# Will this change to a Trainium2 kernel pass its check?

The kernel runs 3 model parts in a row (whispe, codegen350, persimmon) on the 8 cores of one Trainium2 chip. It is written with Tile and Bass and kept as a source tree under src/, which a build step joins into one file. The check builds it, runs it in the instruction-level simulator with the race detector on, and compares the outputs with a reference. The source before the change passes.

## The change

~~~diff
--- a/src/common/consts.py
+++ b/src/common/consts.py
@@ -52,11 +52,13 @@
         rest = (np.arange(P) % HEAD >= ROT).astype(np.float32)[:, None]
         table = nc.inline_tensor(np.concatenate([PARTS[n]() for n in REST] + [rest], axis=1), name="const_table")
         raw, self.tile, self.rest = kit.sb("consts.raw"), kit.sb("consts"), kit.sb("rest")
-        kit.stream.fetch(raw, [(raw[:], table[:, :])], nc.scalar)
-        nc.gpsimd.tensor_copy(self.tile[:], raw[:, :WIDE])
-        nc.gpsimd.tensor_copy(self.rest[:], raw[:, WIDE:])
+        kit.stream.fetch(raw, [(raw[:], table[:, :])], nc.sync)
+        self.raw = raw
         at = 0
         for name, n in REST.items():
             setattr(self, name, self.tile[:, at : at + n])
             at += n
+    def cast_rest(self, kit):
+        kit.nc.gpsimd.tensor_copy(self.tile[:], self.raw[:, :WIDE])
+        kit.nc.gpsimd.tensor_copy(self.rest[:], self.raw[:, WIDE:])
 
--- a/src/common/exchange.py
+++ b/src/common/exchange.py
@@ -1,4 +1,5 @@
 from src.common.dims import GROUPS
+from src.common.order import wait_for
 class Channel:
     def __init__(self, kit, outs, sems, stream=None):
         self.kit = kit
@@ -9,12 +10,14 @@
         return self
     def __exit__(self, *args):
         return self.guard.__exit__(*args)
-    def _send(self, dst, src, **how):
+    def _send(self, dst, src, gate=None, **how):
         sem = self.free.pop(0)
         inc = self.cc.remote_dma_broadcast_einops(dst, src, remote_sem=sem, **how)
+        if gate is not None:
+            wait_for(self.kit, self.cc.last_trigger, gate, "the DMA engines are another exchange's")
         return self.cc.wait_inc(sem, inc, acquire=[dst])
-    def gather(self, dst, src, pattern):
-        return self._send(dst, src, repeat=pattern)
+    def gather(self, dst, src, pattern, gate=None):
+        return self._send(dst, src, gate, repeat=pattern)
     def swap(self, dst, src, pattern):
         return self._send(dst, src, rearrange=pattern)
 def gather(kit, dst, src, pattern, stream=None):
--- a/src/common/norms.py
+++ b/src/common/norms.py
@@ -8,8 +8,21 @@
     nc.vector.bn_aggr(mv[lo:hi, 0:2], raw[lo:hi])
     nc.vector.tensor_scalar(col(2), col(1), EPS, None, ALU.add)
     nc.vector.tensor_scalar(col(3), col(0), -1.0, None, ALU.mult)
-    nc.gpsimd.tensor_tensor(col(4), col(2), kit.consts.power[lo:hi, :], ALU.pow)
-    nc.gpsimd.tensor_tensor(col(5), col(3), col(4), ALU.mult)
+    return root(kit, mv, lo, hi)
+def stats_act(kit, name, x, junk, lo, hi):
+    nc = kit.nc
+    mv, n = kit.sb(name + ".mv"), x.shape[1]
+    col = lambda i: mv[lo:hi, i : i + 1]
+    nc.scalar.activation(junk, x, ACTF.Identity, accum_out=col(0))
+    nc.gpsimd.tensor_scalar(col(3), col(0), -1.0 / n, None, ALU.mult)
+    nc.scalar.activation(junk, x, ACTF.Square, bias=col(3), accum_out=col(1))
+    nc.gpsimd.tensor_scalar(col(2), col(1), 1.0 / n, EPS, ALU.mult, ALU.add)
+    nc.gpsimd.tensor_scalar(col(0), col(3), -1.0, None, ALU.mult)
+    return root(kit, mv, lo, hi)
+def root(kit, mv, lo, hi):
+    col = lambda i: mv[lo:hi, i : i + 1]
+    kit.nc.gpsimd.tensor_tensor(col(4), col(2), kit.consts.power[lo:hi, :], ALU.pow)
+    kit.nc.gpsimd.tensor_tensor(col(5), col(3), col(4), ALU.mult)
     return col(0), col(4), col(5)
 def halves(x):
     return [x[:, c : c + COLS] for c in range(0, x.shape[1], COLS)]
--- a/src/common/vecs.py
+++ b/src/common/vecs.py
@@ -1,27 +1,26 @@
 from src.common.arena import Buf
 from src.common.dims import BF16, F32, P
-def bufs(first, last):
-    return [Buf("rows", (P, P), BF16, first, first), Buf("cols", (P, P), F32, first, last), Buf("cols16", (P, P), BF16, first, last)]
+def bufs(group, first, last):
+    return [Buf(f"{group}.rows", (P, P), BF16, first, first), Buf(f"{group}.cols", (P, P), F32, first, last), Buf(f"{group}.cols16", (P, P), BF16, first, last)]
 class Vecs:
-    def __init__(self, kit, names):
-        self.kit, self.at, n = kit, {}, 0
+    def __init__(self, kit, group, names):
+        self.kit, self.group, self.at, self.n = kit, group, {}, 0
         for name in names:
             count = kit.ins[name].shape[0] // P
-            self.at[name] = (n, count)
-            n += count
-        assert n <= P
-        self.n = n
-    def load(self):
-        self.rows = self.kit.sb("rows")
+            self.at[name] = (self.n, count)
+            self.n += count
+        assert self.n <= P
+    def load(self, queue):
+        self.rows = self.kit.sb(f"{self.group}.rows")
         pairs = []
         for name, (at, count) in self.at.items():
             pairs.append((self.rows[at : at + count, :], self.kit.ins[name].rearrange("(r c) -> r c", c=P)))
-        self.kit.stream.fetch(self.rows, pairs, self.kit.nc.scalar)
-    def turn(self, eye, bank):
+        self.kit.stream.fetch(self.rows, pairs, queue)
+    def turn(self, bank):
         nc, n = self.kit.nc, self.n
         ps = self.kit.ps("vecs.turn", [bank], (P, P), dtype=BF16)
-        nc.tensor.transpose(ps[:, :n], self.rows[:n, :], eye[:n, :n])
-        self.cols, self.cols16 = self.kit.sb("cols"), self.kit.sb("cols16")
+        nc.tensor.transpose(ps[:, :n], self.rows[:n, :], self.kit.consts.eye[:n, :n])
+        self.cols, self.cols16 = self.kit.sb(f"{self.group}.cols"), self.kit.sb(f"{self.group}.cols16")
         nc.vector.tensor_copy(self.cols[:, :n], ps[:, :n])
         nc.vector.tensor_copy(self.cols16[:, :n], ps[:, :n])
     def col(self, name, k=0):
@@ -34,4 +33,13 @@
     def col16(self, name, k=0):
         at, _ = self.at[name]
         return self.cols16[:, at + k : at + k + 1]
+class Groups:
+    def __init__(self, groups):
+        self.home = {name: g for g in groups for name in g.at}
+    def col(self, name, k=0):
+        return self.home[name].col(name, k)
+    def span(self, name):
+        return self.home[name].span(name)
+    def col16(self, name, k=0):
+        return self.home[name].col16(name, k)
 
--- a/src/persimmon/enter.py
+++ b/src/persimmon/enter.py
@@ -4,11 +4,6 @@
 from src.common.norms import center, center_act, stats
 from src.persimmon.config import IN
 FLIP = (6, 7)
-def load(kit):
-    live = kit.live
-    live.y1 = kit.sb("y1")
-    kit.nc.gpsimd.memset(live.y1[0:OWN, WIDTH:IN], 0.0)
-    kit.nc.sync.dma_start(out=live.y1[2 * OWN : 2 * OWN + 1, :], in_=kit.ins["persimmon_b_down"].rearrange("(o c) -> o c", o=1))
 def run(kit):
     nc, live = kit.nc, kit.live
     lo, hi = OWN, 2 * OWN
--- a/src/schedule.py
+++ b/src/schedule.py
@@ -1,4 +1,5 @@
 from contextlib import ExitStack
+from concourse import mybir
 from src.codegen350 import angles, plan as plan2
 from src.codegen350 import attend as attend2, config as config2, down as down2, enter as enter2, finish as finish2, qkv as qkv2, up as up2
 from src.common import consts, softmax, stream, vecs
@@ -7,12 +8,13 @@
 from src.common.exchange import Channel
 from src.common.kit import Kit
 from src.persimmon import config as config3, down as down3, enter as enter3, finish as finish3, merge, plan as plan3, up as up3
-from src.whispe import attend, config, ffn, finish, norm_a, out_proj, plan, qkv
+from src.whispe import attend, begin, config, ffn, finish, out_proj, plan
 STAGES = plan.STAGES + plan2.STAGES + plan3.STAGES
 FIRST, LAST = STAGES[0], STAGES[-1]
 SHARED = [
     *consts.bufs(FIRST, LAST),
-    *vecs.bufs(FIRST, LAST),
+    *vecs.bufs("vecs1", FIRST, plan.FFN),
+    *vecs.bufs("vecs2", FIRST, LAST),
     Buf("y0", (config.ROWS + 1, WIDTH), BF16, FIRST, plan2.FINISH),
     Buf("y0all", (config.ROWS, CORES, WIDTH), BF16, plan2.ENTER, plan2.DOWN),
     Buf("y1", (config2.ROWS + 1, config3.IN), BF16, FIRST, LAST),
@@ -28,33 +30,23 @@
         second(kit)
         third(kit)
 def first(kit):
-    ins = kit.ins
-    kit.consts = consts.Consts(kit)
-    norm_a.load(kit)
-    kit.vecs = vecs.Vecs(kit, config.COLUMNS + config2.COLUMNS + config3.COLUMNS)
-    kit.vecs.load()
-    kit.stream.pump(1)
-    kit.consts.load_rest(kit)
-    kit.live.b_v = kit.sb("whispe.b_v")
-    kit.nc.scalar.dma_start(out=kit.live.b_v[:], in_=ins["whispe_b_v"][:].partition_broadcast(128))
-    softmax.prepare(kit, "whispe", kit.nc.gpsimd.memset)
-    kit.stream.pump(4)
-    kit.vecs.turn(kit.consts.eye, 0)
-    for part in range(2):
-        norm_a.run(kit, part)
-        qkv.run(kit, part)
-    out_proj.load(kit)
-    finish.load(kit)
-    enter3.load(kit)
-    kit.stream.pump(5)
+    tc, engines = kit.tc, mybir.EngineType
+    groups = [vecs.Vecs(kit, "vecs1", config.COLUMNS), vecs.Vecs(kit, "vecs2", config2.COLUMNS + config3.COLUMNS)]
+    kit.vecs = vecs.Groups(groups)
+    with tc.manual_schedule(engines={engines.SP, engines.PE, engines.Activation, engines.DVE, engines.Pool}):
+        kit.consts = consts.Consts(kit)
+        begin.loads(kit, *groups)
+        begin.run(kit, groups[0])
+        kit.consts.cast_rest(kit)
+        groups[1].turn(0)
     attend.run(kit)
+    angles.load(kit)
     out_proj.residual(kit)
     out_proj.run(kit)
     kit.stream.pump(9, gate=kit.live.gate1)
-    angles.load(kit)
     out_proj.keep(kit)
+    angles.run(kit, (2, 3))
     ffn.run(kit)
-    angles.run(kit, (2, 3))
     kit.stream.pump(3)
 def second(kit):
     live = kit.live
@@ -62,9 +54,9 @@
     live.mix, live.hid, live.got = kit.sb("codegen350.mix"), kit.sb("codegen350.hid"), {}
     enter2.run(kit)
     finish.run(kit)
-    finish.store(kit)
     qkv2.turned(kit, qkv2.K, (0, 1))
     kit.stream.pump(8, gate=live.gate2)
+    finish.store(kit, live.gate2)
     qkv2.turned(kit, qkv2.Q, (1,))
     qkv2.values(kit)
     attend2.scores(kit, 1)
--- /dev/null
+++ b/src/whispe/begin.py
@@ -0,0 +1,35 @@
+from src.common import softmax
+from src.whispe import norm_a, out_proj, qkv
+from src.whispe.config import BLOCKS, TILES
+def loads(kit, first, rest):
+    nc = kit.nc
+    norm_a.load(kit)
+    first.load(nc.sync)
+    kit.stream.pump(1)
+    b_v = kit.live.b_v = kit.sb("whispe.b_v")
+    kit.stream.fetch(b_v, [(b_v[:], kit.ins["whispe_b_v"][:].partition_broadcast(128))], nc.sync)
+    kit.consts.load_rest(kit)
+    rest.load(nc.sync)
+    kit.stream.pump(2)
+    out_proj.load(kit)
+    kit.stream.pump(7)
+def run(kit, first):
+    nc = kit.nc
+    softmax.prepare(kit, "whispe", nc.vector.memset)
+    cols, banks = {}, {}
+    for t in range(TILES + 1):
+        if t < TILES:
+            cols[t] = norm_a.sums(kit, t)
+        if t == 1:
+            first.turn(0)
+        if t > 0:
+            j = (t - 1) // norm_a.PER
+            if (t - 1) % norm_a.PER == 0:
+                banks[j] = norm_a.banks_of(kit, j)
+            norm_a.flip(kit, t - 1, cols[t - 1], banks[j])
+        if t > 1 and t % norm_a.PER == 0:
+            norm_a.put(kit, j, banks[j])
+        if t > 2 and t % norm_a.PER == 1:
+            qkv.run(kit, j - 1)
+    qkv.run(kit, BLOCKS - 1)
+
--- a/src/whispe/config.py
+++ b/src/whispe/config.py
@@ -4,7 +4,6 @@
 BLOCKS = TOKENS // BLOCK
 ROWS = BLOCKS * OWN
 TILES = TOKENS // P
-PART = 3 * P
 HIDDEN = 4096
 CHUNK = 512
 CHUNKS = HIDDEN // CHUNK
--- a/src/whispe/finish.py
+++ b/src/whispe/finish.py
@@ -1,16 +1,14 @@
 from src.common.dims import BLOCK, COLS, CORES, OWN
-from src.common.exchange import gather
+from src.common.exchange import Channel
 from src.whispe.config import BLOCKS, ROWS
-def load(kit):
-    kit.live.y0 = kit.sb("y0")
-    kit.nc.sync.dma_start(out=kit.live.y0[ROWS : ROWS + 1, :], in_=kit.ins["codegen350_b_down"].rearrange("(o c) -> o c", o=1))
 def run(kit):
     nc, live = kit.nc, kit.live
     nc.scalar.copy(live.y0[:ROWS, :COLS], live.down[0][:])
     nc.vector.tensor_copy(live.y0[:ROWS, COLS:], live.down[1][:])
-def store(kit):
+def store(kit, gate):
     every = kit.sb("y0all")
-    gather(kit, every[:], kit.live.y0[:ROWS, :], "R p c -> S p R c", stream="out")
+    with Channel(kit, [every[:]], 1, stream="out") as channel:
+        channel.gather(every[:], kit.live.y0[:ROWS, :], "R p c -> S p R c", gate)
     out = kit.outs[0]
     for j in range(BLOCKS):
         rows = out[j * BLOCK : (j + 1) * BLOCK, :].rearrange("(r i) c -> i r c", r=CORES)
--- a/src/whispe/norm_a.py
+++ b/src/whispe/norm_a.py
@@ -1,29 +1,33 @@
-from src.common.dims import ACTF, ALU, BF16, KT, P
-from src.common.norms import center, halves, stats
-from src.whispe.config import PART, TILES
-PER = PART // P
+from src.common.dims import ACTF, ALU, BF16, BLOCK, KT, P
+from src.common.norms import center, center_act, halves, stats, stats_act
+from src.whispe.config import TILES
+PER = BLOCK // P
+BANKS = ((4, 5), (6, 7))
+ON_ACT = (1, 3)
 def load(kit):
     x, nc = kit.ins["whispe_x"], kit.nc
-    kit.live.x = []
-    for t in range(TILES):
-        tile = kit.sb("whispe.x")
+    kit.live.x = [kit.sb("whispe.x") for _ in range(TILES)]
+    for t, tile in enumerate(kit.live.x):
         kit.stream.fetch(tile, [(tile[:], x[t * P : (t + 1) * P, :])], nc.scalar if t % 2 else nc.sync)
-        kit.live.x.append(tile)
     kit.live.h = kit.sb("whispe.h")
-def run(kit, part):
+def sums(kit, t):
+    x = kit.live.x[t]
+    if t in ON_ACT:
+        return stats_act(kit, "whispe.ln", x[:], kit.sb("whispe.n")[:], 0, P)
+    return stats(kit, "whispe.ln", halves(x[:]), 0, P)
+def flip(kit, t, cols, banks):
+    nc, n = kit.nc, kit.sb("whispe.n")
+    (center_act if t in ON_ACT else center)(kit, n[:], kit.live.x[t][:], cols)
+    for k in range(KT):
+        nc.tensor.transpose(banks[k // 4][:, k % 4, t % PER * P : (t % PER + 1) * P], n[:, k * P : (k + 1) * P], kit.consts.eye)
+def banks_of(kit, j):
+    return [kit.ps("whispe.turn", [b], (P, 4, BLOCK), dtype=BF16) for b in BANKS[j % 2]]
+def put(kit, j, banks):
     nc, live = kit.nc, kit.live
-    pair = [kit.ps("whispe.turn", [4 + b], (P, 2, PART), dtype=BF16) for b in range(KT // 2)]
-    for i in range(PER):
-        t = part * PER + i
-        cols = stats(kit, "whispe.ln", halves(live.x[t][:]), 0, P)
-        n = kit.sb("whispe.n")
-        center(kit, n[:], live.x[t][:], cols)
-        for k in range(KT):
-            nc.tensor.transpose(pair[k // 2][:, k % 2, i * P : (i + 1) * P], n[:, k * P : (k + 1) * P], kit.consts.eye)
     for k in range(KT):
-        out, src = live.h[:, k, part * PART : (part + 1) * PART], pair[k // 2][:, k % 2, :]
+        out, src = live.h[:, k, j * BLOCK : (j + 1) * BLOCK], banks[k // 4][:, k % 4, :]
         g, b = kit.vecs.col("whispe_g_a", k), kit.vecs.col("whispe_b_a", k)
-        if k // 2 == 3:
+        if k // 4:
             nc.vector.tensor_scalar(out, src, g, b, ALU.mult, ALU.add)
         else:
             nc.scalar.activation(out, src, ACTF.Identity, bias=b, scale=g)
--- a/src/whispe/out_proj.py
+++ b/src/whispe/out_proj.py
@@ -7,11 +7,15 @@
 def load(kit):
     nc, live = kit.nc, kit.live
     live.xo, live.hi, live.lo = kit.sb("whispe.xo"), kit.sb("whispe.hi"), kit.sb("whispe.lo")
+    live.y0, live.y1 = kit.sb("y0"), kit.sb("y1")
     pid = nc.sync.partition_id()
-    for j in range(BLOCKS):
-        nc.sync.dma_start(out=live.xo[j * OWN : (j + 1) * OWN, :], in_=kit.ins["whispe_x"][bass.ds(pid * OWN + j * BLOCK, OWN), :])
-    for tile, name in ((live.xo, "whispe_b_o"), (live.hi, "whispe_b_down")):
-        nc.sync.dma_start(out=tile[ROWS : ROWS + 1, :], in_=kit.ins[name].rearrange("(o c) -> o c", o=1))
+    row = lambda name: kit.ins[name].rearrange("(o c) -> o c", o=1)
+    pairs = [(live.xo[j * OWN : (j + 1) * OWN, :], kit.ins["whispe_x"][bass.ds(pid * OWN + j * BLOCK, OWN), :]) for j in range(BLOCKS)]
+    kit.stream.fetch(live.xo, pairs + [(live.xo[ROWS : ROWS + 1, :], row("whispe_b_o"))], nc.sync)
+    kit.stream.fetch(live.hi, [(live.hi[ROWS : ROWS + 1, :], row("whispe_b_down"))], nc.sync)
+    kit.stream.fetch(live.y0, [(live.y0[ROWS : ROWS + 1, :], row("codegen350_b_down"))], nc.sync)
+    kit.stream.fetch(live.y1, [(live.y1[2 * OWN : 2 * OWN + 1, :], row("persimmon_b_down"))], nc.sync)
+    nc.vector.memset(live.y1[0:OWN, WIDTH:], 0.0)
 def residual(kit):
     nc, live = kit.nc, kit.live
     live.out = [kit.ps("whispe.o", [b], (ROWS, COLS)) for b in OUT]
--- a/src/whispe/plan.py
+++ b/src/whispe/plan.py
@@ -6,7 +6,7 @@
 NORM, QKV, ATTEND, OUT, FFN, FINISH = STAGES
 BUFS = [
     Buf("whispe.x", (P, WIDTH), BF16, NORM, NORM, TILES),
-    Buf("whispe.n", (P, WIDTH), BF16, NORM, NORM, 3),
+    Buf("whispe.n", (P, WIDTH), BF16, NORM, NORM, 4),
     Buf("whispe.ln.raw", (P, 2, 6), F32, NORM, NORM, TILES),
     Buf("whispe.ln.mv", (P, 6), F32, NORM, NORM, TILES),
     Buf("whispe.h", (P, KT, TOKENS), BF16, NORM, QKV),
--- a/src/whispe/qkv.py
+++ b/src/whispe/qkv.py
@@ -1,24 +1,20 @@
-from src.common.dims import ACTF, ALU, HEAD, KT, P
+from src.common.dims import ACTF, ALU, BLOCK, HEAD, KT, P
 from src.common.softmax import ROWS
-from src.whispe.config import PART, TOKENS
 BANKS = (0, 1, 2, 3)
-def run(kit, part):
+def run(kit, j):
     nc, live = kit.nc, kit.live
     w = kit.stream.get("whispe.qkv")
     weight = lambda i, k: w[:, (i * KT + k) * P : (i * KT + k + 1) * P]
-    span = slice(part * PART, (part + 1) * PART)
+    span = slice(j * BLOCK, (j + 1) * BLOCK)
     for i, (dst, bias) in enumerate(((live.q, "whispe_b_q"), (live.k, "whispe_b_k"))):
-        ps = kit.ps("whispe.proj", BANKS, (P, PART))
+        ps = kit.ps("whispe.proj", BANKS, (P, BLOCK))
         for k in range(KT):
             nc.tensor.matmul(ps[:], lhsT=weight(i, k), rhs=live.h[:, k, span], start=k == 0, stop=k == KT - 1)
         col = kit.vecs.col(bias)
-        for h, (lo, hi) in enumerate(ROWS):
-            if i == 0:
-                nc.scalar.activation(dst[h][lo:hi, span], ps[lo:hi, :], ACTF.Identity, bias=col[lo:hi, :])
-            else:
-                nc.vector.tensor_scalar(dst[h][lo:hi, span], ps[lo:hi, :], col[lo:hi, :], None, ALU.add)
-    for i in range(PART // P):
-        t = part * (PART // P) + i
+        (alo, ahi), (blo, bhi) = ROWS
+        nc.scalar.activation(dst[0][alo:ahi, span], ps[alo:ahi, :], ACTF.Identity, bias=col[alo:ahi, :])
+        nc.vector.tensor_scalar(dst[1][blo:bhi, span], ps[blo:bhi, :], col[blo:bhi, :], None, ALU.add)
+    for t in range(BLOCK // P * j, BLOCK // P * (j + 1)):
         ps = kit.ps("whispe.proj", BANKS, (P, 2, HEAD))
         for k in range(KT):
             nc.tensor.matmul(ps[:], lhsT=live.h[:, k, t * P : (t + 1) * P], rhs=weight(2, k), start=k == 0, stop=k == KT - 1)
~~~

## Review

The change moves loads to nc.sync, adds a gate to finish.store and wraps the start in manual_schedule. How does src/common/stream.py order its fetches, and what does pump with a gate wait for?

~~~text
$ cat -n src/common/stream.py | sed -n '1,46p'
1	from dataclasses import dataclass
2	from src.common.arena import Buf
3	from src.common.dims import BF16, P
4	from src.common.order import wait_for
5	SLOT = 4096
6	SLOTS = 16
7	SEMS = 12
8	TICKS = 16
9	@dataclass
10	class Load:
11	    name: str
12	    last: str
13	    views: list
14	def bufs(loads, first):
15	    return [Buf(f"ring{s}", (P, SLOT), BF16, first, loads[s::SLOTS][-1].last) for s in range(SLOTS)]
16	class Stream:
17	    def __init__(self, kit, loads):
18	        self.kit, self.slots, self.loads, self.next, self.ring = kit, {}, loads, 0, 0
19	        self.sems = [kit.tc.alloc_semaphore(f"stream{i}") for i in range(SEMS)]
20	    def fetch(self, tile, pairs, queue, gate=None):
21	        sem = self.sems[self.ring % SEMS]
22	        self.ring += 1
23	        with self.kit.tc.tile_critical(name="fetch", done={(sem, TICKS * len(pairs)): [tile[:]]}) as section:
24	            for out, view in pairs:
25	                queue.dma_start(out=out, in_=view).then_inc(sem, TICKS)
26	        if gate is not None:
27	            wait_for(self.kit, section, gate, "the exchange has the DMA engines")
28	    def pump(self, count, gate=None):
29	        for load in self.loads[self.next : self.next + count]:
30	            slot, at, pairs = self.kit.arena.take(f"ring{self.next % SLOTS}"), 0, []
31	            for view in load.views:
32	                n = 1
33	                for x in view.shape[1:]:
34	                    n *= x
35	                dst = slot[:, at : at + n]
36	                if len(view.shape) == 3:
37	                    dst = dst.rearrange("p (a b) -> p a b", a=view.shape[1])
38	                pairs.append((dst, view))
39	                at += n
40	            assert at <= SLOT, load.name
41	            self.fetch(slot, pairs, self.kit.nc.sync, gate)
42	            gate = None
43	            self.slots[load.name] = slot
44	            self.next += 1
45	    def get(self, name):
46	        return self.slots[name]
~~~

Stream.fetch takes sems[ring % 12] with 16 per pair and no order of its own between fetches on one semaphore. Where does src/common/arena.py place each Buf, and does it refuse an overlap of live tiles?

~~~text
$ cat -n src/common/arena.py | sed -n '1,56p'
1	from dataclasses import dataclass
2	from math import prod
3	from src.common.dims import BANK, BF16, F32
4	LIMIT = 204 * 1024
5	@dataclass(frozen=True)
6	class Buf:
7	    name: str
8	    shape: tuple
9	    dtype: object
10	    first: str
11	    last: str
12	    count: int = 1
13	    @property
14	    def bytes(self):
15	        size = prod(self.shape[1:]) * (2 if self.dtype is BF16 else 4)
16	        return -(-size // 32) * 32
17	def plan(bufs, stages):
18	    at = {s: i for i, s in enumerate(stages)}
19	    slots = [(b, i) for b in bufs for i in range(b.count)]
20	    slots.sort(key=lambda x: (-(at[x[0].last] - at[x[0].first] + 1) * x[0].bytes, x[0].name, x[1]))
21	    placed, out = [], {}
22	    for b, i in slots:
23	        lo, hi = at[b.first], at[b.last]
24	        assert lo <= hi, b
25	        taken = sorted((o, o + n) for o, n, l, h in placed if l <= hi and lo <= h)
26	        off = 0
27	        for s, e in taken:
28	            if off + b.bytes <= s:
29	                break
30	            off = max(off, e)
31	        placed.append((off, b.bytes, lo, hi))
32	        out[b.name, i] = off
33	    top = max(o + n for o, n, _, _ in placed)
34	    assert top <= LIMIT, f"the plan needs {top} bytes per partition"
35	    return out
36	class Arena:
37	    def __init__(self, tc, bufs, stages):
38	        self.bufs = {b.name: b for b in bufs}
39	        assert len(self.bufs) == len(bufs)
40	        self.offsets = plan(bufs, stages)
41	        self.turn = {}
42	        self.tc = tc
43	    def open(self, stack):
44	        self.sbuf = stack.enter_context(self.tc.sbuf_pool(name="arena", bufs=1))
45	        self.psum = stack.enter_context(self.tc.psum_pool(name="banks", bufs=1))
46	        return self
47	    def take(self, name):
48	        b = self.bufs[name]
49	        n = self.turn[name] = self.turn.get(name, -1) + 1
50	        return self.sbuf.tile(list(b.shape), b.dtype, name=f"{name}_{n}".replace(".", "_"), offset=self.offsets[name, n % b.count])
51	    def bank(self, name, index, shape, dtype=F32):
52	        n = self.turn[name] = self.turn.get(name, -1) + 1
53	        return self.psum.tile(list(shape), dtype, name=f"{name}_{n}".replace(".", "_"), offset=index * BANK)
54	    def turn_of(self, name, banks, shape, dtype=F32):
55	        n = self.turn.get(name, -1) + 1
56	        return self.bank(name, banks[n % len(banks)], shape, dtype)
~~~

arena.plan places by stage and the tile is taken at that offset. The critical section with its done counts is used in src/common/stream.py line 23, and begin is put under manual_schedule by the change. Which pages of docs/ define the two?

~~~text
$ grep -rnE 'manual_schedule|tile_critical|done=|alloc_semaphore' docs
(library or docs, not printed)
~~~

The page programming-models/02-tile.md treats critical sections, their semaphores and manual order. Which tiles does src/codegen350/angles.py take in load and run, now that both stand earlier, and which constants do they read?

~~~text
$ cat -n src/codegen350/angles.py | sed -n '1,22p'
1	from src.codegen350.config import TILES, TOKENS
2	from src.common.consts import ROT
3	from src.common.dims import ACTF, BF16, P
4	N = ROT // 2
5	def load(kit):
6	    kit.live.angles = kit.sb("codegen350.angles")
7	    for i, name in enumerate(("cos", "sin")):
8	        kit.nc.sync.dma_start(out=kit.live.angles[:, i], in_=kit.ins["codegen350_" + name].rearrange("(a p) i -> p a i", p=P))
9	def run(kit, banks):
10	    nc, live = kit.nc, kit.live
11	    flat = kit.sb("codegen350.turned")
12	    for i, name in enumerate(("cos", "sin")):
13	        ps = kit.ps("codegen350.turn", banks[:1], (N, TOKENS), dtype=BF16)
14	        for a in range(TILES):
15	            nc.tensor.transpose(ps[:, a * P : (a + 1) * P], live.angles[:, i, a, :], kit.consts.eye)
16	        nc.vector.tensor_copy(flat[:, i, :], ps[:])
17	        wide = kit.ps("codegen350.spread", banks[1:], (P, TOKENS))
18	        nc.tensor.matmul(wide[:], lhsT=kit.consts.spread[:N, :], rhs=flat[:, i, :], start=True, stop=True)
19	        out = kit.sb("codegen350." + name)
20	        bias = kit.consts.rest[:] if name == "cos" else 0.0
21	        nc.scalar.activation(out[:], wide[:], ACTF.Identity, bias=bias)
22	        setattr(live, name, out)
~~~

In which stages does src/codegen350/plan.py let the angle buffers and codegen350 tiles live?

~~~text
$ cat -n src/codegen350/plan.py | sed -n '1,31p'
1	from src.codegen350.config import BLOCKS, HT, ROWS, TILES, TOKENS
2	from src.common.arena import Buf
3	from src.common.consts import ROT
4	from src.common.dims import BF16, BLOCK, CORES, F32, KT, P, WIDTH
5	from src.common.heads import PITCH
6	STAGES = ["codegen350.enter", "codegen350.qkv", "codegen350.attend", "codegen350.up", "codegen350.down", "codegen350.finish"]
7	ENTER, QKV, ATTEND, UP, DOWN, FINISH = STAGES
8	BUFS = [
9	    Buf("codegen350.ln.raw", (ROWS, 2, 6), F32, ENTER, ENTER),
10	    Buf("codegen350.ln.mv", (ROWS, 6), F32, ENTER, ENTER),
11	    Buf("codegen350.n", (ROWS, WIDTH), BF16, ENTER, ENTER),
12	    Buf("codegen350.own", (P, KT, ROWS), BF16, ENTER, QKV),
13	    Buf("codegen350.h", (P, CORES, KT, ROWS), BF16, ENTER, DOWN),
14	    Buf("codegen350.angles", (P, 2, TILES, ROT // 2), BF16, ENTER, ENTER),
15	    Buf("codegen350.turned", (ROT // 2, 2, TOKENS), BF16, ENTER, ENTER),
16	    Buf("codegen350.cos", (P, TOKENS), BF16, ENTER, DOWN),
17	    Buf("codegen350.sin", (P, TOKENS), BF16, ENTER, DOWN),
18	    Buf("codegen350.byc", (P, TOKENS), BF16, QKV, DOWN, 2),
19	    Buf("codegen350.bys", (P, TOKENS), BF16, QKV, DOWN, 2),
20	    Buf("codegen350.flat", (P, TOKENS), BF16, QKV, QKV),
21	    *[Buf(f"codegen350.{x}{h}", (P, TOKENS), BF16, ENTER, DOWN) for x in "qk" for h in range(2)],
22	    Buf("codegen350.v", (P, TILES, 2, PITCH), BF16, ENTER, DOWN),
23	    Buf("codegen350.neg", (P, 2), BF16, ATTEND, DOWN, 4),
24	    Buf("codegen350.p", (P, 2, BLOCK), BF16, ATTEND, DOWN, 6),
25	    Buf("codegen350.rec", (P, 2, 1), F32, ATTEND, DOWN, 4),
26	    Buf("codegen350.rows", (P, 2, P), BF16, ATTEND, DOWN, 2),
27	    Buf("codegen350.mix", (P, BLOCKS, BLOCK), BF16, ATTEND, DOWN),
28	    Buf("codegen350.hid", (P, HT, BLOCKS, BLOCK), BF16, UP, DOWN),
29	    Buf("codegen350.part", (P, 2, WIDTH), BF16, DOWN, FINISH, 2),
30	    Buf("codegen350.got", (P, 2, WIDTH), BF16, DOWN, FINISH, 2),
31	]
~~~

Which banks, tiles and constants does src/whispe/ffn.py use after angles.run has been moved in front of it?

~~~text
$ cat -n src/whispe/ffn.py | sed -n '1,36p'
1	from src.common.dims import ACTF, COLS, KT, P, WIDTH
2	from src.whispe.config import CHUNK, CHUNKS, ROWS
3	UP, DOWN = (4, 5), (6, 7)
4	PER = CHUNK // P
5	def up(kit, c):
6	    nc, live = kit.nc, kit.live
7	    w = kit.stream.get(f"whispe.up{c}").rearrange("p (k c) -> p k c", c=CHUNK)
8	    ps, hid = kit.ps("whispe.up", UP, (P, PER, ROWS)), kit.sb("whispe.hid")
9	    for m in range(PER):
10	        for k in range(KT):
11	            nc.tensor.matmul(ps[:, m, :], lhsT=w[:, k, m * P : (m + 1) * P], rhs=live.h2[:, k, :], start=k == 0, stop=k == KT - 1)
12	        nc.scalar.activation(hid[:, m, :], ps[:, m, :], ACTF.Gelu_apprx_tanh, bias=kit.vecs.col("whispe_b_up", c * PER + m))
13	    return hid
14	def down(kit, c, hid):
15	    nc, live = kit.nc, kit.live
16	    w = kit.stream.get(f"whispe.down{c}").rearrange("p (k c) -> p k c", c=WIDTH)
17	    for n, ps in enumerate(live.down):
18	        for m in range(PER):
19	            last = c == CHUNKS - 1 and m == PER - 1
20	            rhs = w[:, m, n * COLS : (n + 1) * COLS]
21	            nc.tensor.matmul(ps[:], lhsT=hid[:, m, :], rhs=rhs, start=False, stop=last, skip_group_check=True)
22	def residual(kit):
23	    nc, live = kit.nc, kit.live
24	    live.down = [kit.ps("whispe.down", [b], (ROWS, COLS)) for b in DOWN]
25	    for n, ps in enumerate(live.down):
26	        cols = slice(n * COLS, (n + 1) * COLS)
27	        nc.tensor.matmul(ps[:], lhsT=kit.consts.pick3[: ROWS + 1, :], rhs=live.hi[: ROWS + 1, cols], start=True, stop=False, skip_group_check=True)
28	        nc.tensor.matmul(ps[:], lhsT=kit.consts.eye[:ROWS, :ROWS], rhs=live.lo[:, cols], start=False, stop=False, skip_group_check=True)
29	def run(kit):
30	    before = up(kit, 0)
31	    residual(kit)
32	    for c in range(1, CHUNKS):
33	        hid = up(kit, c)
34	        down(kit, c - 1, before)
35	        before = hid
36	    down(kit, CHUNKS - 1, before)
~~~

Open hazard: angles (ENTER) is taken before out_proj, and cos, sin, turned before ffn, so bytes may be shared with whispe tiles. Which sizes do the constants of src/common have?

~~~text
$ grep -rnE '^[A-Z][A-Z0-9_, ]* = ' src/common
src/common/arena.py:4:LIMIT = 204 * 1024
src/common/dims.py:2:P = 128
src/common/dims.py:3:CORES = 8
src/common/dims.py:4:GROUPS = [list(range(CORES))]
src/common/dims.py:5:BLOCK = 256
src/common/dims.py:6:OWN = BLOCK // CORES
src/common/dims.py:7:HALF = OWN // 2
src/common/dims.py:8:WIDTH = 1024
src/common/dims.py:9:KT = WIDTH // P
src/common/dims.py:10:HEAD = 64
src/common/dims.py:11:COLS = 512
src/common/dims.py:12:BANK = 2048
src/common/dims.py:13:EPS = 1e-05
src/common/dims.py:14:BF16 = mybir.dt.bfloat16
src/common/dims.py:15:F32 = mybir.dt.float32
src/common/dims.py:16:ACTF = mybir.ActivationFunctionType
src/common/dims.py:17:ALU = mybir.AluOpType
src/common/dims.py:18:AXES = ("core_a", "core_b", "hbm")
src/common/stream.py:5:SLOT = 4096
src/common/stream.py:6:SLOTS = 16
src/common/stream.py:7:SEMS = 12
src/common/stream.py:8:TICKS = 16
src/common/consts.py:4:MASKED = -(2.0**100)
src/common/consts.py:5:ROT = 32
src/common/consts.py:31:PARTS = {"eye": lambda: np.eye(P, dtype=np.float32), "pick3": lambda: _pick(3 * OWN), "pick2": lambda: _pick(2 * OWN)}
src/common/consts.py:33:WIDTHS = {"eye": P, "pick3": 3 * OWN, "pick2": 2 * OWN, "turn": P, "mask": P, "spread": P, "fold": 2 * OWN}
src/common/consts.py:34:REST = {n: w for n, w in WIDTHS.items() if n != "eye"}
src/common/consts.py:35:WIDE = sum(REST.values())
src/common/softmax.py:3:ROWS = ((0, HEAD), (HEAD, P))
src/common/softmax.py:4:EXTRA = (HEAD, 0)
src/common/heads.py:4:PITCH = HEAD + 2
src/common/heads.py:5:STEPS = BLOCK // P
~~~

Offsets in arena.plan need every Buf with its bytes and life; which TILES, TOKENS, ROWS, COLUMNS and loads does src/whispe/config.py set?

~~~text
$ cat -n src/whispe/config.py | sed -n '1,24p'
1	from src.common.dims import AXES, BLOCK, KT, OWN, P
2	from src.common.stream import Load
3	TOKENS = 768
4	BLOCKS = TOKENS // BLOCK
5	ROWS = BLOCKS * OWN
6	TILES = TOKENS // P
7	PART = 3 * P
8	HIDDEN = 4096
9	CHUNK = 512
10	CHUNKS = HIDDEN // CHUNK
11	SCALE = 0.125
12	SPEC = {f"whispe_w_{x}": (None, AXES) for x in "qkv"} | {f"whispe_b_{x}": (AXES,) for x in "qkv"}
13	COLUMNS = [f"whispe_{x}" for x in ("g_a", "b_a", "b_q", "b_k", "g_m", "b_m", "b_up")]
14	def loads(ins):
15	    k_tiles = lambda name: ins["whispe_" + name].rearrange("(k p) c -> p k c", p=P)
16	    out = [Load("whispe.qkv", "whispe.qkv", [k_tiles("w_q"), k_tiles("w_k"), k_tiles("w_v")])]
17	    w_o = k_tiles("w_o")
18	    out += [Load(f"whispe.o{h}", "whispe.out", [w_o[:, h * KT // 2 : (h + 1) * KT // 2, :]]) for h in range(2)]
19	    up, down = k_tiles("w_up"), k_tiles("w_down")
20	    per = CHUNK // P
21	    for c in range(CHUNKS):
22	        out.append(Load(f"whispe.up{c}", "whispe.ffn", [up[:, :, c * CHUNK : (c + 1) * CHUNK]]))
23	        out.append(Load(f"whispe.down{c}", "whispe.ffn", [down[:, c * per : (c + 1) * per, :]]))
24	    return out
~~~

Which sizes and loads does src/codegen350/config.py set for the ring slots, and which COLUMNS go to vecs2?

~~~text
$ cat -n src/codegen350/config.py | sed -n '1,19p'
1	from src.common.dims import AXES, BLOCK, OWN, P
2	from src.common.stream import Load
3	TOKENS = 512
4	BLOCKS = TOKENS // BLOCK
5	ROWS = BLOCKS * OWN
6	TILES = TOKENS // P
7	HIDDEN = 512
8	HT = HIDDEN // P
9	SCALE = 0.125
10	SPEC = {f"codegen350_w_{x}": (None, AXES) for x in ("q", "k", "v", "up")} | {f"codegen350_w_{x}": (AXES, None) for x in ("o", "down")}
11	SPEC["codegen350_b_up"] = (AXES,)
12	COLUMNS = [f"codegen350_{x}" for x in ("g_a", "b_a", "b_up")]
13	def loads(ins):
14	    k_tiles = lambda name: ins["codegen350_" + name].rearrange("(k p) c -> p k c", p=P)
15	    return [
16	        Load("codegen350.qkvo", "codegen350.down", [k_tiles("w_q"), k_tiles("w_k"), k_tiles("w_v"), k_tiles("w_o")]),
17	        Load("codegen350.up", "codegen350.down", [k_tiles("w_up")]),
18	        Load("codegen350.down", "codegen350.down", [k_tiles("w_down")]),
19	    ]
~~~

Which loads, with which last stages, and which IN and COLUMNS does src/persimmon/config.py set?

~~~text
$ cat -n src/persimmon/config.py | sed -n '1,14p'
1	from src.common.dims import AXES, P
2	from src.common.stream import Load
3	IN = 2048
4	HIDDEN = 1024
5	HT = HIDDEN // P
6	SPEC = {"persimmon_w_up": (None, AXES), "persimmon_b_up": (AXES,), "persimmon_w_down": (AXES, None)}
7	COLUMNS = [f"persimmon_{x}" for x in ("g_m", "b_m", "b_up")]
8	PAIR = 2
9	def loads(ins):
10	    up = ins["persimmon_w_up"].rearrange("(k p) c -> p k c", p=P)
11	    down = ins["persimmon_w_down"].rearrange("(k p) c -> p k c", p=P)
12	    half = IN // P // 2
13	    out = [Load(f"persimmon.up{u}", "persimmon.enter", [up[:, h + PAIR * u : h + PAIR * (u + 1), :] for h in (0, half)]) for u in range(half // PAIR)]
14	    return out + [Load(f"persimmon.down{u}", "persimmon.down", [down[:, PAIR * u : PAIR * (u + 1), :]]) for u in range(HT // PAIR)]
~~~

Which buffers and stages does src/persimmon/plan.py add to the placement, so that the offsets of angles, cos, sin and turned can be worked out?

~~~text
$ cat -n src/persimmon/plan.py | sed -n '1,21p'
1	from src.common.arena import Buf
2	from src.common.dims import BF16, BLOCK, COLS, CORES, F32, KT, OWN, P, WIDTH
3	from src.persimmon.config import HIDDEN, HT, IN
4	STAGES = ["persimmon.enter", "persimmon.up", "persimmon.down", "persimmon.finish"]
5	ENTER, UP, DOWN, FINISH = STAGES
6	BUFS = [
7	    Buf("persimmon.half", (P, HIDDEN), F32, "codegen350.down", UP, 2),
8	    Buf("persimmon.w", (P, KT, HIDDEN), BF16, "codegen350.down", UP),
9	    Buf("persimmon.bias", (P, HT), F32, "codegen350.down", UP),
10	    Buf("persimmon.ln.raw", (2 * OWN, 2, 6), F32, ENTER, ENTER),
11	    Buf("persimmon.ln.mv", (2 * OWN, 6), F32, ENTER, ENTER),
12	    Buf("persimmon.n", (2 * OWN, WIDTH), BF16, ENTER, ENTER),
13	    Buf("persimmon.own", (P, KT, OWN), BF16, ENTER, UP),
14	    Buf("persimmon.h", (P, CORES, KT, OWN), BF16, ENTER, UP),
15	    Buf("persimmon.r", (P, BLOCK), F32, UP, UP, 3),
16	    Buf("persimmon.hid", (P, HT, BLOCK), BF16, UP, DOWN),
17	    Buf("persimmon.part", (P, 2, COLS), BF16, DOWN, FINISH, 4),
18	    Buf("persimmon.got", (P, 2, COLS), BF16, DOWN, FINISH, 4),
19	    Buf("y2", (P, COLS), BF16, DOWN, FINISH),
20	    Buf("y2all", (P, CORES, COLS), BF16, DOWN, FINISH),
21	]
~~~

By arena.plan, angles (lives in ENTER) lands at 111616 and turned at 109568, inside ring14 at 106496 to 114688, which lives to FFN and holds load 14, whispe.down5. What do the docs say of tiles at one offset: who waits for whom?

~~~text
$ grep -rnE 'offset=|[Dd]eadlock|shares? bytes|same bytes' docs/trainium-docs/programming-models/02-tile.md
(library or docs, not printed)
~~~

The docs lines say a tile's first write waits for the last use of tiles written earlier on its bytes, in SBUF and PSUM. Angles then ring14 then turned would close a ring of waits if both transposes of angles.run use one bank. Both codegen350.turn tiles sit in bank 2, so the ring of waits closes. accum_out behaviour and the code around gate2 stayed unopened. Does the check stop on the cycle?

## Verdict

1. The change moves angles.load ahead of pump(9) and angles.run ahead of ffn.run. Before, angles.load followed pump(9) and angles.run followed ffn.run (schedule.py).
2. By arena.plan, at codegen350.enter the free gap after y0all (90112 to 106496) holds n (2048 bytes), own (1024), turned (2048) and angles (256): turned at 109568, angles at 111616. ring14 (last ffn) lies at 106496 to 114688, and load 14 is whispe.down5, fetched in pump(9), loads 10 to 18.
3. Tile makes a tile's first write wait for the last use of tiles written earlier on its bytes. Before: down5, then angles, then turned; one direction.
4. Now: angles, then down5, then turned. The down5 fetch waits for the last transpose of angles (angles.py 15). The sine transpose waits in bank 2 (line 13) for the cosine copy into turned (line 16). That copy waits for ffn.down(5), which needs the down5 fetch. This cycle decides it.
5. Closed: whispe.turn tiles fill one bank each (4*256*2 = 2048); vecs1 columns end at ffn.py 12.
6. Open, weighed lower: the late gate2 on the send, accum_out in stats_act, and partition_id offsets in a section.

Forecast: deadlock.

## The check

~~~text
tile_stack_whispe_codegen350_persimmon.py: 39 modules, 1176 lines
E   concourse.bass_interp.DeadlockException: Deadlock detected!
E   Tile ring14_0_911 (needed by I-2411, InstRemoteWaitInc from src/common/stream.py:23) is waiting for a slot of tag 'offset=106496 bytes=8192 bufs=1 align_bytes=32' of pool 'arena' (bufs=1); live tiles on the bytes of that tag's free slots: codegen350_angles_0_837.
E   Tile y0all_0_1475 (needed by I-1477, InstRemoteDMABroadcastHostgenTriggerAnt from src/common/exchange.py:8) is waiting for a slot of tag 'offset=90112 bytes=16384 bufs=1 align_bytes=32' of pool 'arena' (bufs=1); live tiles on the bytes of that tag's free slots: ring0_1_921, ring1_1_926.
E   Tile codegen350_h_0_1398 (needed by I-1399, InstRemoteDMABroadcastHostgenTriggerAnt from src/common/exchange.py:8) is waiting for a slot of tag 'offset=126976 bytes=8192 bufs=1 align_bytes=32' of pool 'arena' (bufs=1); all of that tag's slots are held by ring2_1_931.
E   Tile codegen350_turn_1_951 (needed by I-952, InstMatmult from src/codegen350/angles.py:15) is waiting for a slot of tag 'offset=4096 bytes=2048 bufs=1 align_bytes=32' of pool 'banks' (bufs=1); all of that tag's slots are held by codegen350_turn_0_941.
E   If the tiles on a line above must be live at the same time, raise bufs= for their tag or give some of them another tag.
E   If tiles on the same bytes must be live at the same time, give one of them other bytes, for example with offset= or a larger ring window.
Core 0 deadlocked waiting for tile slot ring14_0_911 (space=SB, bytes=1048576, tag=Some("offset=106496 bytes=8192 bufs=1 align_bytes=32_arena_95")) in I-2411
Core 0 deadlocked waiting for tile slot y0all_0_1475 (space=SB, bytes=2097152, tag=Some("offset=90112 bytes=16384 bufs=1 align_bytes=32_arena_95")) in I-1477
Core 0 deadlocked waiting for tile slot codegen350_h_0_1398 (space=SB, bytes=1048576, tag=Some("offset=126976 bytes=8192 bufs=1 align_bytes=32_arena_95")) in I-1399
Core 0 deadlocked waiting for tile slot codegen350_turn_1_951 (space=PSUM, bytes=262144, tag=Some("offset=4096 bytes=2048 bufs=1 align_bytes=32_banks_98")) in I-952
(cores stuck: [0]; every core's waits and its program are in check.log)
1 failed
~~~

## Finding the cause

The check did stop on the cycle: ring14_0 waits for bytes held by codegen350_angles_0, and codegen350_turn_1 waits for bank 2 held by turn_0. The patch starts the planned life of angles and turned where they are now used. Does the build order the kernel with these lives?

The message names ring14_0 at offset 106496 waiting for codegen350_angles_0, and codegen350_turn_1 waiting for codegen350_turn_0 in bank 2. src/codegen350/plan.py lines 14 and 15 give angles and turned a life in ENTER, so arena.plan puts them at 111616 and 109568, inside ring14, which holds whispe.down5 until the ffn. The change in src/schedule.py takes angles before pump(9) and runs angles.run before ffn.run. The down5 fetch then waits for the sine transpose of angles (angles.py line 15), which waits in bank 2 for the cosine copy into turned (line 16), which waits for the down5 matmuls. The order moved, while the planned lives stayed at ENTER.

~~~diff
--- a/src/codegen350/plan.py
+++ b/src/codegen350/plan.py
@@ -11,8 +11,8 @@
     Buf("codegen350.n", (ROWS, WIDTH), BF16, ENTER, ENTER),
     Buf("codegen350.own", (P, KT, ROWS), BF16, ENTER, QKV),
     Buf("codegen350.h", (P, CORES, KT, ROWS), BF16, ENTER, DOWN),
-    Buf("codegen350.angles", (P, 2, TILES, ROT // 2), BF16, ENTER, ENTER),
-    Buf("codegen350.turned", (ROT // 2, 2, TOKENS), BF16, ENTER, ENTER),
+    Buf("codegen350.angles", (P, 2, TILES, ROT // 2), BF16, "whispe.out", ENTER),
+    Buf("codegen350.turned", (ROT // 2, 2, TOKENS), BF16, "whispe.out", ENTER),
     Buf("codegen350.cos", (P, TOKENS), BF16, ENTER, DOWN),
     Buf("codegen350.sin", (P, TOKENS), BF16, ENTER, DOWN),
     Buf("codegen350.byc", (P, TOKENS), BF16, QKV, DOWN, 2),
~~~

The build likely orders the kernel, since angles and turned no longer lie on a ring slot that lives into the ffn: turned should move to 135168, where whispe.h has ended. The run then likely passes; the hazards left open weigh little.

~~~text
tile_stack_whispe_codegen350_persimmon.py: 39 modules, 1176 lines
Relative error of output 0 in the simulator: 3.338e-03
Relative error of output 1 in the simulator: 4.806e-03
Relative error of output 2 in the simulator: 5.596e-03
1 passed
~~~

## Why

The change to src/schedule.py calls angles.load before pump(9) and angles.run before ffn.run, while src/codegen350/plan.py kept the lives of angles and turned at ENTER, which put both on ring14's bytes. The down5 fetch into ring14 waited for the sine transpose of angles, that transpose for bank 2, and bank 2 for the cosine copy into turned, which stood behind the down5 matmuls. The build's message shows ring14_0 behind angles_0 and turn_1 behind turn_0; the wait of turned follows from offsets and order. Starting both lives at "whispe.out" passed; the runs do not isolate which was needed. In these runs, on ring14's bytes, angles and turned both after down5 held, angles before and turned after it failed, and lives that kept both off ring14 held with the early use.

Read before the verdict: src/common/stream.py:1-46, src/common/arena.py:1-56, src/codegen350/angles.py:1-22, src/codegen350/plan.py:1-31, src/whispe/ffn.py:1-36, src/whispe/config.py:1-24, src/codegen350/config.py:1-19, src/persimmon/config.py:1-14, src/persimmon/plan.py:1-21.
